# Will this change to a Trainium2 kernel pass its check?

The kernel runs 3 model parts in a row (gptneo, yuan, nllbd) on the 8 cores of one Trainium2 chip. It is written with Tile and Bass and kept as a source tree under src/, which a build step joins into one file. The check builds it, runs it in the instruction-level simulator with the race detector on, and compares the outputs with a reference. The source before the change passes.

## The change

~~~diff
--- a/src/common/vectors.py
+++ b/src/common/vectors.py
@@ -3,6 +3,7 @@
          "nllbd_g_c": (64, 8), "nllbd_b_c": (72, 8), "nllbd_g_m": (80, 8), "nllbd_b_m": (88, 8)}
 BIASES = {"gptneo_b_up": (0, 8), "nllbd_b_up": (8, 4), "nllbd_b_q": (12, 1), "nllbd_b_k": (13, 1), "nllbd_b_v": (14, 1),
           "nllbd_b_cq": (15, 1), "nllbd_b_ck": (16, 1), "nllbd_b_cv": (17, 1)}
+ROWS = {v: at - 8 for v, (at, _) in BIASES.items() if at >= 8}
 EARLY = ("gptneo_g_m", "gptneo_b_m", "gptneo_b_up")
 EARLY_GAINS, EARLY_BIASES = 32, 8
 def place(arena):
--- a/src/nllbd/claim.py
+++ b/src/nllbd/claim.py
@@ -1,4 +1,4 @@
-ON_DVE = ("n_stat", "n_xn", "n_h", "n_q", "n_p", "n_pt", "n_mt", "n_hid", "n_part", "n_ys", "n_out0", "n_out1")
+ON_DVE = ("n_stat", "n_xn", "n_h", "n_q", "n_p", "n_pt", "n_mt", "n_hid", "n_part", "n_ys", "n_out0", "n_out1", "n_t", "n_qkv")
 ON_ACT = ("n_e", "n_xn", "n_h", "n_hid", "n_part")
 def run(k):
     for n in ON_DVE:
--- a/src/nllbd/config.py
+++ b/src/nllbd/config.py
@@ -6,9 +6,9 @@
 TURN_BANKS = (2, 3)
 MEM_BANKS = (4, 5, 6)
 CK_BANK, CV_BANK = 7, 4
-QKV_BANKS = (4, 5, 6)
+PRODUCT_BANK = 6
 SELF_BANK, SELF_TURN, SELF_MIX = 7, 2, 3
-CQ_BANK, CROSS_BANKS, CROSS_TURN, CROSS_MIX = 6, (4, 5), (2, 3), 7
+CROSS_BANKS, CROSS_TURN, CROSS_MIX = (4, 5), (2, 3), 7
 ON_DVE = 5
 WARM_BANK = 7
 UP_BANKS, DOWN_BANKS, SUM_BANK = (4, 5), (6, 7), 4
--- a/src/nllbd/cross.py
+++ b/src/nllbd/cross.py
@@ -1,19 +1,15 @@
-from src.common import soft, warm
-from src.nllbd import mixing
-from src.nllbd.config import CQ_BANK, CROSS_BANKS, CROSS_MIX, CROSS_TURN, MEM_TILES, TILES
-from src.nllbd.self_in import query
-def run(k, tiles, landed):
-    nc, pe, h = k.nc, k.pe, k.sb("n_h")
-    out = k.bank(CQ_BANK)[:, 0:128]
-    pe.wait(landed)
-    for t in range(TILES):
-        pe.wait(tiles[t])
-        m = nc.tensor.matmul(out=out, lhsT=k.sb("n_wcq")[:, t, :], rhs=h[:, t, :], start=t == 0, stop=t == TILES - 1)
-    q = query(k, out, "nllbd_b_cq", pe.mark(m))
-    pe.wait(q)
+from src.common import evac, soft, turn, warm
+from src.nllbd import mixing, raw
+from src.nllbd.config import CROSS_BANKS, CROSS_MIX, CROSS_TURN, MEM_TILES, PRODUCT_BANK, TURN_BANKS
+def run(k, tiles, minus, root):
+    nc, pe, rows = k.nc, k.pe, k.sb("n_qkv")
+    out = k.bank(PRODUCT_BANK)[:, 0:128]
+    pe.wait(raw.applied(k, rows[:, 0:128], out, 384, 128, raw.products(k, tiles, ("cq",), out, None), minus, root))
+    q = turn.blocks(k, TURN_BANKS[0], [rows[:, 0:128]])
+    pe.wait(evac.copy(k, k.dve, k.sb("n_q")[:], k.half(TURN_BANKS[0])[:, 0:128], q))
     s = [k.bank(b)[:, 0:384] for b in CROSS_BANKS]
     ready = [pe.mark(nc.tensor.matmul(out=s[i], lhsT=k.sb("n_q")[:], rhs=k.sb("n_ck")[:, i, :], start=True, stop=True)) for i in range(2)]
-    warm.run(k, CQ_BANK, 10)
+    warm.run(k, PRODUCT_BANK, 10)
     e, p, cv = k.sb("n_e"), k.sb("n_p"), k.sb("n_cv")
     ready = soft.rows(k, s, [e[:, i, :] for i in range(2)], [p[:, i, :] for i in range(2)], k.sb("n_stat")[:, 24:28], ready)
     groups = [([p[:, i, a * 128:a * 128 + 128] for a in range(MEM_TILES)], [cv[:, a, i, :] for a in range(MEM_TILES)]) for i in range(2)]
--- a/src/nllbd/loads.py
+++ b/src/nllbd/loads.py
@@ -13,17 +13,18 @@
 def memory(k, after):
     k.sp.wait(*after)
     _whole(k, "n_mem", "mem", MEM_TILES)
-    _tiled(k, ("ck", "cv"))
+    _tiled(k, ("q", "k", "v", "ck", "cv"))
 def self_weights(k, after):
-    qkv = _tiled(k, ("q", "k", "v"), after)
+    k.sp.wait(*after)
     line = _line(k, "n_bo", "o")
     _whole(k, "n_wo", "w_o", TILES)
-    return qkv, line
+    _tiled(k, ("cq",))
+    return line
 def cross_weights(k, after):
-    q, = _tiled(k, ("cq",), after)
+    k.sp.wait(*after)
     line = _line(k, "n_bco", "co")
     _whole(k, "n_wco", "w_co", TILES)
-    return q, line
+    return line
 def mlp_weights(k, after):
     up = k.stream.load("n_up", k.ins["nllbd_w_up"].rearrange("(p k) n -> p k n", k=TILES), after=after)
     return up, _whole(k, "n_down", "w_down", HIDDEN)
--- a/src/nllbd/memory.py
+++ b/src/nllbd/memory.py
@@ -1,7 +1,7 @@
 from src.common import evac, turn
 from src.common.vectors import bias
 from src.common.kinds import FN, OP
-from src.nllbd.config import CK_BANK, CV_BANK, MEM_BANKS, MEM_TILES, TILES
+from src.nllbd.config import CK_BANK, CV_BANK, MEM_BANKS, MEM_TILES, SCALE, TILES
 def turned(k):
     mem, memt, points = k.sb("n_mem"), k.sb("n_memt"), []
     for a in range(MEM_TILES):
@@ -22,9 +22,10 @@
     p = k.pe.mark(m)
     ck, b = k.sb("n_ck"), bias(k, "nllbd_b_ck")
     k.dve.wait(p)
-    k.dve.mark(nc.vector.tensor_scalar(out=ck[0:64, 0, :], in0=out[0:64], scalar1=b[0:64], scalar2=None, op0=OP.add))
+    k.dve.mark(nc.vector.tensor_scalar(out=ck[0:64, 0, :], in0=out[0:64], scalar1=b[0:64], scalar2=SCALE, op0=OP.add, op1=OP.mult))
     k.act.wait(p)
-    k.act.mark(nc.scalar.activation(out=ck[64:128, 1, :], in_=out[64:128], func=FN.Identity, bias=b[64:128], scale=1.0))
+    k.act.wait(k.act.mark(nc.scalar.mul(out=k.sb("n_bck")[64:128], in_=b[64:128], mul=SCALE)))
+    k.act.mark(nc.scalar.activation(out=ck[64:128, 1, :], in_=out[64:128], func=FN.Identity, bias=k.sb("n_bck")[64:128], scale=SCALE))
     out = k.bank(CV_BANK)[:, 0:384].rearrange("p (a f) -> p a f", a=MEM_TILES)
     for a in range(MEM_TILES):
         for t in range(TILES):
--- a/src/nllbd/plan.py
+++ b/src/nllbd/plan.py
@@ -7,6 +7,7 @@
                ("n_kp", [128, 2, 128], BF), ("n_vp", [128, 2, 128], BF))
     arena.plan("flow", 0, ("n_xn", [128, 1024], BF), ("n_h", [128, 8, 128], BF), ("n_q", [128, 128], BF), ("n_e", [128, 2, 384], F32), ("n_p", [128, 2, 384], BF),
                ("n_pt", [128, 6, 128], BF), ("n_mt", [128, 128], BF), ("n_hid", [128, 4, 128], BF), ("n_part", [128, 8, 128], BF), ("n_ys", [128, 128], BF),
-               ("n_out0", [128, 512], BF), ("n_out1", [128, 512], BF), ("n_y1", [128, 2048], BF), ("n_stat", [128, 32], F32))
+               ("n_out0", [128, 512], BF), ("n_out1", [128, 512], BF), ("n_y1", [128, 2048], BF), ("n_stat", [128, 32], F32), ("n_shift", [128, 16], F32),
+               ("n_gw", [128, 512], F32), ("n_bw", [128, 512], F32), ("n_t", [128, 384], F32), ("n_qkv", [128, 384], BF), ("n_bck", [128, 1], F32))
     arena.plan("mail", 16 * KB, ("mixa", [128, 8, 128], BF), ("mixc", [128, 8, 128], BF), ("parts1", [128, 8, 128], BF), ("y2", [128, 8, 128], BF))
 
--- /dev/null
+++ b/src/nllbd/raw.py
@@ -0,0 +1,64 @@
+from src.common import evac, norm, turn, warm
+from src.common.consts import EPS
+from src.common.kinds import FN, OP
+from src.common.vectors import GAINS, ROWS, gain
+from src.nllbd.config import TILES, TURN_BANKS, WARM_BANK
+from src.nllbd.residual import banks
+HALF = TILES // 2
+def constants(k, which, names, at, bank):
+    nc, pe, n = k.nc, k.pe, 128 * len(names)
+    out = k.bank(bank)
+    for dest, vector in (("n_gw", "nllbd_g_" + which), ("n_bw", "nllbd_b_" + which)):
+        col, _ = GAINS[vector]
+        for j, name in enumerate(names):
+            w, part = k.sb("n_w" + name), out[:, j * 128:j * 128 + 128]
+            for t in range(TILES):
+                v = k.sb("gains_b")[:, col + t:col + t + 1].broadcast_to([128, 128])
+                m = nc.tensor.matmul(out=part, lhsT=v, rhs=w[:, t, :], start=j == t == 0, stop=False, skip_group_check=True)
+            if dest == "n_bw" and name != "v":
+                row = ROWS["nllbd_b_" + name]
+                pick = k.sb("ident")[0:10, row:row + 1].broadcast_to([10, 128])
+                m = nc.tensor.matmul(out=part, lhsT=pick, rhs=k.sb("bias_rows1")[:], start=False, stop=False, skip_group_check=True)
+        p = evac.copy(k, k.dve, k.sb(dest)[:, at:at + n], out[:, 0:n], pe.mark(m))
+        pe.wait(p)
+def shift_by(k, rows, ready):
+    nc, dve, stat = k.nc, k.dve, k.sb("n_shift")
+    for i, piece in enumerate(rows):
+        dve.wait(ready)
+        p = dve.mark(nc.vector.bn_stats(out=stat[:, 4 + 6 * i:10 + 6 * i], in_=piece))
+    dve.wait(p)
+    dve.wait(dve.mark(nc.vector.bn_aggr(out=stat[:, 0:2], in_=stat[:, 4:4 + 6 * len(rows)])))
+    return dve.mark(nc.vector.tensor_scalar(out=stat[:, 2:3], in0=stat[:, 0:1], scalar1=-1.0, scalar2=None, op0=OP.mult))
+def turned(k, which, ready, shifted, warmth):
+    nc, act, dve = k.nc, k.act, k.dve
+    x, xb, h, stat, shift = banks(k), k.sb("n_xn"), k.sb("n_h"), k.sb("n_stat"), k.sb("n_shift")
+    halves = [xb[:, 0:512], xb[:, 512:1024]]
+    dve.wait(ready[0], shifted)
+    first = dve.mark(nc.vector.tensor_scalar(out=halves[0], in0=x[0], scalar1=shift[:, 0:1], scalar2=None, op0=OP.subtract))
+    act.wait(ready[1], shifted)
+    second = act.mark(nc.scalar.activation(out=halves[1], in_=x[1], func=FN.Identity, bias=shift[:, 2:3], scale=1.0))
+    warm.run(k, WARM_BANK, warmth)
+    k.pe.wait(first, second)
+    low = turn.blocks(k, TURN_BANKS[0], [xb[:, t::TILES] for t in range(HALF)])
+    high = turn.blocks(k, TURN_BANKS[1], [xb[:, t::TILES] for t in range(HALF, TILES)])
+    p = norm.moments(k, halves, stat, [first, second])
+    dve.wait(p)
+    minus = dve.mark(nc.vector.tensor_scalar(out=stat[:, 3:4], in0=stat[:, 0:1], scalar1=-1.0, scalar2=None, op0=OP.mult))
+    g = gain(k, "nllbd_g_" + which)
+    tiles = turn.scaled_dve(k, TURN_BANKS[0], h, g[:, 0:HALF], None, low) + turn.scaled_act(k, TURN_BANKS[1], h[:, HALF:TILES, :], g[:, HALF:TILES], None, high)
+    return tiles, minus, norm.inverse_root(k, stat[:, 2:3], stat[:, 1:2], EPS["nllbd"], p)
+def products(k, tiles, names, out, landed):
+    for j, name in enumerate(names):
+        k.pe.wait(landed)
+        for t in range(TILES):
+            k.pe.wait(tiles[t])
+            m = k.nc.tensor.matmul(out=out[:, j * 128:j * 128 + 128], lhsT=k.sb("n_h")[:, t, :], rhs=k.sb("n_w" + name)[:, t, :],
+                                   start=j == t == 0, stop=t == TILES - 1, skip_group_check=True)
+    return k.pe.mark(m)
+def applied(k, out, product, at, n, ready, minus, root):
+    nc, dve, stat, t = k.nc, k.dve, k.sb("n_stat"), k.sb("n_t")[:, 0:n]
+    dve.wait(ready, minus)
+    p = dve.mark(nc.vector.scalar_tensor_tensor(out=t, in0=k.sb("n_gw")[:, at:at + n], scalar=stat[:, 3:4], in1=product, op0=OP.mult, op1=OP.add))
+    dve.wait(p, root)
+    return dve.mark(nc.vector.scalar_tensor_tensor(out=out, in0=t, scalar=stat[:, 2:3], in1=k.sb("n_bw")[:, at:at + n], op0=OP.mult, op1=OP.add))
+
--- a/src/nllbd/self_in.py
+++ b/src/nllbd/self_in.py
@@ -1,30 +1,23 @@
-from src.common.vectors import bias
+from src.common import evac, turn
 from src.common.kinds import FN, OP
-from src.nllbd.config import QKV_BANKS, SCALE, TILES
-def query(k, source, name, ready):
-    k.dve.wait(ready)
-    return k.dve.mark(k.nc.vector.tensor_scalar(out=k.sb("n_q")[:], in0=source, scalar1=bias(k, name), scalar2=SCALE, op0=OP.add, op1=OP.mult))
-def run(k, tiles, landed):
-    nc, pe, act, h = k.nc, k.pe, k.act, k.sb("n_h")
-    banks = [k.bank(b)[:, 0:128] for b in QKV_BANKS]
-    done = []
-    for i, n in enumerate("qkv"):
-        w = k.sb("n_w" + n)
-        pe.wait(landed[i])
-        for t in range(TILES):
-            pe.wait(tiles[t])
-            a, b = (h, w) if n == "v" else (w, h)
-            m = nc.tensor.matmul(out=banks[i], lhsT=a[:, t, :], rhs=b[:, t, :], start=t == 0, stop=t == TILES - 1)
-        done.append(pe.mark(m))
-    q = query(k, banks[0], "nllbd_b_q", done[0])
-    act.wait(done[1])
-    k.dve.wait(done[1])
-    b, kp = bias(k, "nllbd_b_k"), k.sb("n_kp")
-    kp = (act.mark(nc.scalar.activation(out=kp[0:64, 0, :], in_=banks[1][0:64], func=FN.Identity, bias=b[0:64], scale=1.0)),
-          k.dve.mark(nc.vector.tensor_scalar(out=kp[64:128, 1, :], in0=banks[1][64:128], scalar1=b[64:128], scalar2=None, op0=OP.add)))
-    k.dve.wait(done[2])
+from src.nllbd import raw
+from src.nllbd.config import PRODUCT_BANK, SCALE, TURN_BANKS
+NAMES = ("q", "k", "v")
+def run(k, tiles, minus, root):
+    nc, rows, kp, vp = k.nc, k.sb("n_qkv"), k.sb("n_kp"), k.sb("n_vp")
+    out = k.bank(PRODUCT_BANK)[:, 0:384]
+    p = raw.applied(k, rows[:], out, 0, 384, raw.products(k, tiles, NAMES, out, None), minus, root)
+    k.pe.wait(p)
+    q = turn.blocks(k, TURN_BANKS[0], [rows[:, 0:128]])
+    key = turn.blocks(k, TURN_BANKS[1], [rows[:, 128:256]])
+    source = k.half(TURN_BANKS[1])[:, 0:128]
+    k.act.wait(key)
+    k0 = k.act.mark(nc.scalar.activation(out=kp[0:64, 0, :], in_=source[0:64], func=FN.Copy, scale=SCALE))
+    q = evac.copy(k, k.dve, k.sb("n_q")[:], k.half(TURN_BANKS[0])[:, 0:128], q)
+    k.dve.wait(key)
+    k1 = k.dve.mark(nc.vector.tensor_scalar(out=kp[64:128, 1, :], in0=source[64:128], scalar1=SCALE, scalar2=None, op0=OP.mult))
+    k.pool.wait(p)
     for i in range(2):
-        own = slice(i * 64, i * 64 + 64)
-        vp = k.dve.mark(nc.vector.tensor_copy(out=k.sb("n_vp")[:, i, own], in_=banks[2][:, own]))
-    return q, kp, vp
+        v = k.pool.mark(nc.gpsimd.tensor_copy(out=vp[:, i, i * 64:i * 64 + 64], in_=rows[:, 256 + i * 64:320 + i * 64]))
+    return q, (k0, k1), v
 
--- a/src/nllbd/self_mix.py
+++ b/src/nllbd/self_mix.py
@@ -1,6 +1,6 @@
 from src.common import soft, warm
 from src.nllbd import mixing
-from src.nllbd.config import QKV_BANKS, SELF_BANK, SELF_MIX, SELF_TURN
+from src.nllbd.config import PRODUCT_BANK, SELF_BANK, SELF_MIX, SELF_TURN
 def mask(k):
     k.nc.tensor.matmul(out=k.bank(SELF_BANK)[:, 0:256], lhsT=k.sb("ident")[:], rhs=k.sb("mask")[:], start=True, stop=False)
 def run(k, q, kp, vp):
@@ -8,7 +8,7 @@
     k.pe.wait(q, *kp)
     m = k.nc.tensor.matmul(out=s, lhsT=k.sb("n_q")[:], rhs=k.sb("n_kp")[:].rearrange("p h r -> p (h r)"), start=False, stop=True)
     point = k.pe.mark(m)
-    warm.run(k, QKV_BANKS[0], 10)
+    warm.run(k, PRODUCT_BANK, 10)
     pr = [p[:, i, 0:128] for i in range(2)]
     ready = soft.rows(k, [s[:, i * 128:i * 128 + 128] for i in range(2)], [e[:, i, 0:128] for i in range(2)], pr, k.sb("n_stat")[:, 24:28], [point],
                       s.rearrange("p (h r) -> p h r", h=2))
--- a/src/schedule.py
+++ b/src/schedule.py
@@ -3,8 +3,8 @@
 from src.common.kernel import Kernel
 from src.gptneo import down, loads as g_loads, norm as g_norm, plan as g_plan, reduce, up
 from src.gptneo.config import TURN_BANKS
-from src.nllbd.config import CQ_BANK, UP_BANKS, WARM_BANK
-from src.nllbd import claim, cross, finish, loads as n_loads, memory, mlp, plan as n_plan, residual, rows, self_in, self_mix
+from src.nllbd.config import PRODUCT_BANK, UP_BANKS, WARM_BANK
+from src.nllbd import claim, cross, finish, loads as n_loads, memory, mlp, plan as n_plan, raw, residual, rows, self_in, self_mix
 from src.yuan import keys, loads as y_loads, norm as y_norm, out, plan as y_plan, project, rope, scores, soften, values
 from src.yuan.config import AHEAD, CHUNKS, EARLY
 def shards(cols, rows, vec):
@@ -74,26 +74,29 @@
     with k.stage("yuan_out"):
         claim.run(k)
         out.run(k)
+        residual.begin(k)
+        shifted = raw.shift_by(k, [k.sb("y0")[:, c * 512:c * 512 + 512] for c in range(2)], None)
+        raw.constants(k, "a", self_in.NAMES, 0, PRODUCT_BANK)
         memory_turned = memory.turned(k)
-        residual.begin(k)
-        memory.projected(k, memory_turned)
     x.gather(k.arena.peek("y1")[:], k.arena.peek("y_ys")[:])
     with k.stage("nllbd_self"):
         ready = residual.add_first(k)
-        qkv, line = n_loads.self_weights(k, ready[:1])
-        tiles = rows.normed(k, residual.banks(k), "a", ready, 26)
+        line = n_loads.self_weights(k, ready[:1])
         self_mix.mask(k)
-        self_mix.run(k, *self_in.run(k, tiles, qkv))
+        self_mix.run(k, *self_in.run(k, *raw.turned(k, "a", ready, shifted, 10)))
         residual.add_bias(k, "n_bo", line)
-        warm.run(k, WARM_BANK, 36)
     x.gather(k.arena.peek("mixa")[:], k.arena.peek("n_mt")[:])
+    with k.stage("nllbd_memory"):
+        memory.projected(k, memory_turned)
+        raw.constants(k, "c", ("cq",), 384, PRODUCT_BANK)
+        warm.run(k, PRODUCT_BANK, 8)
     with k.stage("nllbd_cross"):
         come, ready = residual.add_projected(k, "mixa", "n_wo")
-        q, line = n_loads.cross_weights(k, (come,))
-        tiles = rows.normed(k, residual.banks(k), "c", ready)
-        cross.run(k, tiles, q)
+        line = n_loads.cross_weights(k, (come,))
+        shifted = raw.shift_by(k, residual.banks(k)[:1], ready[0])
+        cross.run(k, *raw.turned(k, "c", ready, shifted, 8))
         residual.add_bias(k, "n_bco", line)
-        warm.run(k, CQ_BANK, 24)
+        warm.run(k, PRODUCT_BANK, 24)
     nc.sync.dma_start(out=outs[0][:, :], in_=k.arena.peek("y0")[:])
     x.gather(k.arena.peek("mixc")[:], k.arena.peek("n_mt")[:])
     with k.stage("yuan_rows"):
~~~

## Review

The change reorders NLLB-decoder work, adds src/nllbd/raw.py and new tiles in the flow arena. The first question is how src/schedule.py orders the stages, loads and gathers around the changed lines.

~~~text
$ cat -n src/schedule.py | sed -n '1,80p'
1	from src.common import consts, vectors, warm
2	from src.common.exchange import Exchange
3	from src.common.kernel import Kernel
4	from src.gptneo import down, loads as g_loads, norm as g_norm, plan as g_plan, reduce, up
5	from src.gptneo.config import TURN_BANKS
6	from src.nllbd.config import CQ_BANK, UP_BANKS, WARM_BANK
7	from src.nllbd import claim, cross, finish, loads as n_loads, memory, mlp, plan as n_plan, residual, rows, self_in, self_mix
8	from src.yuan import keys, loads as y_loads, norm as y_norm, out, plan as y_plan, project, rope, scores, soften, values
9	from src.yuan.config import AHEAD, CHUNKS, EARLY
10	def shards(cols, rows, vec):
11	    heads = (None, cols[1], None, None)
12	    return {**g_loads.shards(cols, rows, vec), **y_loads.shards(cols, heads), **n_loads.shards(cols, rows, vec)}
13	def run(tc, ins, outs, stack):
14	    k = Kernel(tc, ins, outs, stack)
15	    nc = tc.nc
16	    consts.place(k.arena)
17	    vectors.place(k.arena)
18	    g_plan.place(k.arena)
19	    y_plan.place(k.arena)
20	    n_plan.place(k.arena)
21	    x = Exchange(k, stack, ["parts0", "y0", "mix", "y1", "mixa", "mixc", "parts1", "y2"], 8)
22	    with k.stage("gptneo"):
23	        landed = g_loads.inputs(k)
24	        ups, downs = g_loads.weights(k)
25	        small = vectors.load_early(k)
26	        ident = consts.make(k)
27	        late = vectors.load_late(k)
28	        k.table("exp")
29	        spread = vectors.spread_early(k, small, ident, TURN_BANKS[1])
30	        h = g_norm.run(k, landed, spread, ident)
31	        k.table("gelu")
32	        hid, up_read = up.run(k, h, ups)
33	        key_loads = [y_loads.cache(k, "k", c, (up_read,)) for c in range(AHEAD)]
34	        y_loads.weights(k)
35	        k.table("exp")
36	        vectors.spread_late(k, late, TURN_BANKS[0])
37	        down.run(k, hid, downs)
38	    x.swap_rows(k.arena.peek("parts0")[:], k.arena.peek("g_part")[:])
39	    free, turned = {}, []
40	    with k.stage("yuan_keys"):
41	        landed = key_loads + [y_loads.cache(k, "k", c, ()) for c in range(AHEAD, CHUNKS)]
42	        for c in range(EARLY):
43	            turned.append(keys.turn_chunk(k, c, landed[c], free))
44	    with k.stage("gptneo_sum"):
45	        reduce.run(k)
46	    x.gather_rows(k.arena.peek("y0")[:], k.arena.peek("g_ys")[:])
47	    with k.stage("yuan"):
48	        for c in range(EARLY, AHEAD):
49	            turned.append(keys.turn_chunk(k, c, landed[c], free))
50	        warm.run(k, WARM_BANK, 48)
51	        tiles, root = y_norm.run(k)
52	        qk, v, projected = project.run(k, tiles, root)
53	        turned.append(keys.turn_chunk(k, AHEAD, landed[AHEAD], free))
54	        qt, new = rope.run(k, qk)
55	        k.pool.wait(projected)
56	        memory.clear(k)
57	        emptied, kept = [], []
58	        for c in range(CHUNKS):
59	            if len(turned) < CHUNKS:
60	                turned.append(keys.turn_chunk(k, len(turned), landed[len(turned)], free))
61	            scored = scores.chunk(k, c, turned[c][0], qt, emptied, kept)
62	        landed = [y_loads.cache(k, "v", c, (turned[c][1],)) for c in range(CHUNKS)]
63	        normed, diag = soften.rows(k, kept[-1], new)
64	        weights = soften.columns(k, normed)
65	        values.begin(k, v, diag)
66	        for c in range(CHUNKS):
67	            mixed = values.chunk(k, c, landed[c], weights)
68	            if c % values.HALF == values.HALF - 1:
69	                values.finish(k, c // values.HALF, mixed)
70	        y_loads.out_weights(k, mixed)
71	        n_loads.memory(k, (projected, scored, kept[-1]))
72	        warm.run(k, WARM_BANK, 44)
73	    x.gather(k.arena.peek("mix")[:], k.arena.peek("y_mt")[:].rearrange("e h t -> e (h t)"))
74	    with k.stage("yuan_out"):
75	        claim.run(k)
76	        out.run(k)
77	        memory_turned = memory.turned(k)
78	        residual.begin(k)
79	        memory.projected(k, memory_turned)
80	    x.gather(k.arena.peek("y1")[:], k.arena.peek("y_ys")[:])
~~~

Lines 71 to 80 of src/schedule.py show n_loads.memory issued before the mix gather, then claim, out and memory work. Which tiles does each arena plan place, and at which offsets, in the whole of src?

~~~text
$ grep -rnE 'arena\.plan|\(\"[a-z0-9_]+\", \[128|KB' src
src/gptneo/plan.py:3:    arena.plan("flow", 0, ("g_up", [128, 16, 1024], BF), ("g_down", [128, 8, 2048], BF))
src/gptneo/plan.py:4:    arena.plan("work", 0, ("g_x", [128, 2048], BF), ("g_xn", [128, 2048], BF), ("g_h", [128, 16, 128], BF))
src/gptneo/plan.py:5:    arena.plan("work", 12 * 1024, ("g_stat", [128, 28], F32))
src/gptneo/plan.py:6:    arena.plan("work", 4 * 1024, ("g_part", [128, 2048], BF), ("g_hid", [128, 8, 128], BF))
src/gptneo/plan.py:7:    arena.plan("work", 12 * 1024, ("g_ys", [16, 2048], BF))
src/gptneo/plan.py:8:    arena.plan("mail", 0, ("parts0", [128, 2048], BF), ("y0", [128, 2048], BF))
src/nllbd/plan.py:2:KB = 1024
src/nllbd/plan.py:4:    arena.plan("keys", 0, *((f"n_w{n}", [128, 8, 128], BF) for n in ("q", "k", "v", "cq", "ck", "cv")), ("n_wo", [128, 8, 1024], BF),
src/nllbd/plan.py:5:               ("n_wco", [128, 8, 1024], BF), ("n_up", [128, 8, 512], BF), ("n_down", [128, 4, 1024], BF), ("n_bo", [1, 1024], BF), ("n_bco", [1, 1024], BF))
src/nllbd/plan.py:6:    arena.plan("near", 0, ("n_mem", [128, 3, 1024], BF), ("n_memt", [128, 8, 384], BF), ("n_ck", [128, 2, 384], BF), ("n_cv", [128, 3, 2, 128], BF),
src/nllbd/plan.py:7:               ("n_kp", [128, 2, 128], BF), ("n_vp", [128, 2, 128], BF))
src/nllbd/plan.py:8:    arena.plan("flow", 0, ("n_xn", [128, 1024], BF), ("n_h", [128, 8, 128], BF), ("n_q", [128, 128], BF), ("n_e", [128, 2, 384], F32), ("n_p", [128, 2, 384], BF),
src/nllbd/plan.py:9:               ("n_pt", [128, 6, 128], BF), ("n_mt", [128, 128], BF), ("n_hid", [128, 4, 128], BF), ("n_part", [128, 8, 128], BF), ("n_ys", [128, 128], BF),
src/nllbd/plan.py:10:               ("n_out0", [128, 512], BF), ("n_out1", [128, 512], BF), ("n_y1", [128, 2048], BF), ("n_stat", [128, 32], F32))
src/nllbd/plan.py:11:    arena.plan("mail", 16 * KB, ("mixa", [128, 8, 128], BF), ("mixc", [128, 8, 128], BF), ("parts1", [128, 8, 128], BF), ("y2", [128, 8, 128], BF))
src/common/arena.py:3:KB = 1024
src/common/arena.py:5:    "flow": 64 * KB,
src/common/arena.py:6:    "keys": 64 * KB,
src/common/arena.py:7:    "near": 32 * KB,
src/common/arena.py:8:    "mail": 24 * KB,
src/common/arena.py:9:    "work": 16 * KB,
src/common/arena.py:10:    "fixed": 7 * KB,
src/common/arena.py:15:        hold = stack.enter_context(nc.sbuf_tensor("arena", [128, sum(REGIONS.values())], mybir.dt.uint8))
src/common/consts.py:6:    arena.plan("fixed", 0, ("ident_f", [128, 128], F32), ("ident", [128, 128], BF), ("eighth", [128, 128], BF), ("fold_f", [128, 2 * SPAN], F32), ("fold", [128, 2 * SPAN], BF), ("blocks", [128, RUN], F32),
src/common/consts.py:7:               ("mask", [128, 256], BF), ("ones", [1, 128], BF), ("slots_f", [128, 16], F32), ("slots", [128, 16], BF), ("eps", [128, 2], F32), ("pad", [128, 2], F32))
src/common/vectors.py:9:    arena.plan("fixed", 2336, ("gains_b", [128, 96], BF), ("gains", [128, 96], F32), ("bias_rows0", [8, 128], BF), ("bias_rows1", [10, 128], BF),
src/common/vectors.py:10:               ("biases", [128, 18], F32), ("turn_row", [1, 128], BF), ("turn", [128, 128], F32), ("g_bd", [4, 512], BF), ("n_bd", [1, 128], BF))
src/yuan/plan.py:3:KB = 1024
src/yuan/plan.py:5:    arena.plan("flow", 0, *((f"y_kv{c}", [128, BLOCKS, 128], BF) for c in range(CHUNKS)))
src/yuan/plan.py:6:    arena.plan("keys", 0, ("y_kt", [128, CHUNKS * BLOCKS, 128], BF))
src/yuan/plan.py:7:    arena.plan("keys", 44 * KB, ("y_pn", [128, RUN, PACK, 2, SPAN], BF))
src/yuan/plan.py:8:    arena.plan("near", 0, *((f"y_w{n}", [128, 16, 256], BF) for n in "qkvo"))
src/yuan/plan.py:9:    arena.plan("near", 16 * KB, ("y_blk", [128, PACK, 2, RUN, GROUPS], BF))
src/yuan/plan.py:10:    arena.plan("work", 0, ("y_h", [128, 16, 128], BF), ("y_qk", [128, 4, 2, 64], F32), ("y_t1", [128, 4, 2, 64], F32), ("y_t2", [128, 4, 2, 64], F32),
src/yuan/plan.py:11:               ("y_rot", [128, 4, 2, 64], BF), ("y_qt", [128, 128, 2], BF), ("y_dg", [128, 2, 128], BF), ("y_pe", [128, RUN, 2, SPAN], F32),
src/yuan/plan.py:12:               ("y_mt", [128, 2, 128], BF), ("y_vnew", [128, 2, 128], BF), ("y_ys", [128, 256], BF))
src/yuan/plan.py:13:    arena.plan("work", 0, ("y_high", [128, RUN, GROUPS, PACK], BF), ("y_low", [128, RUN, GROUPS, PACK], BF))
src/yuan/plan.py:14:    arena.plan("near", 0, ("y_own0", [128, BLOCKS, PACK, 2], F32), ("y_own1", [128, BLOCKS, PACK, 2], F32), ("y_sum", [128, BLOCKS, PACK], F32))
src/yuan/plan.py:15:    arena.plan("work", 6 * KB, ("y_sq1", [128, 1024], BF), ("y_sq2", [128, 1024], BF))
src/yuan/plan.py:16:    arena.plan("fixed", 7 * KB - 64, ("y_stat", [128, 16], F32))
(41 lines in all)
~~~

Those lines show y_kv0 on and the NLLB flow tiles both placed from offset 0 of flow. Hazards: n_shift, n_gw, n_bw and n_bck over y_kv; n_wq, n_wk, n_wv and n_wcq loads over y_kt; PRODUCT_BANK 6 reuse. How do the arena and its peek and plan functions place tiles, and does the arena impose any wait when tiles overlap?

~~~text
$ cat -n src/common/arena.py | sed -n '1,60p'
1	from concourse import mybir
2	from src.common.kinds import BF, F32
3	KB = 1024
4	REGIONS = {
5	    "flow": 64 * KB,
6	    "keys": 64 * KB,
7	    "near": 32 * KB,
8	    "mail": 24 * KB,
9	    "work": 16 * KB,
10	    "fixed": 7 * KB,
11	}
12	WIDTH = {BF: 2, F32: 4}
13	class Arena:
14	    def __init__(self, nc, stack):
15	        hold = stack.enter_context(nc.sbuf_tensor("arena", [128, sum(REGIONS.values())], mybir.dt.uint8))
16	        self.nc, self.start, self.tensors, self.used = nc, {}, {}, set()
17	        at = nc.lookup_mloc(hold).addr
18	        assert at % 32 == 0
19	        for region, size in REGIONS.items():
20	            self.start[region], at = at, at + size
21	    def plan(self, region, at, *rows):
22	        for name, shape, dtype in rows:
23	            size = WIDTH[dtype]
24	            for n in shape[1:]:
25	                size *= n
26	            size = -(-size // 32) * 32
27	            assert at + size <= REGIONS[region], f"{name} ends at {at + size} of {region}"
28	            self.tensors[name] = self.nc.alloc_sbuf_tensor_at(name, shape, dtype, offset=self.start[region] + at)
29	            at += size
30	    def peek(self, name):
31	        return self.tensors[name]
32	    def __getitem__(self, name):
33	        self.used.add(name)
34	        return self.tensors[name]
~~~

The kernel class decides how stages work. What does stage do in src/common/kernel.py?

~~~text
$ cat -n src/common/kernel.py | sed -n '1,80p'
1	from contextlib import contextmanager
2	from src.common.arena import Arena
3	from src.common.banks import Banks
4	from src.common.lane import Lane
5	from src.common.stream import Stream
6	class Kernel:
7	    def __init__(self, tc, ins, outs, stack):
8	        nc = tc.nc
9	        self.tc, self.nc, self.ins, self.outs = tc, nc, ins, outs
10	        self.arena, self.banks = Arena(nc, stack), Banks(nc)
11	        self.sb, self.bank, self.half = self.arena.__getitem__, self.banks.floats, self.banks.halves
12	        self.pe, self.act = Lane(tc, "pe", nc.tensor), Lane(tc, "act", nc.scalar)
13	        self.dve, self.pool = Lane(tc, "dve", nc.vector), Lane(tc, "pool", nc.gpsimd)
14	        self.sp = Lane(tc, "sp", nc.sync)
15	        self.lanes = [self.pe, self.act, self.dve, self.pool, self.sp]
16	        self.section, self.done = 0, None
17	        self.stream = Stream(self)
18	        self.tables = {"exp": "natural_log_exp_and_others", "gelu": "gelu_apprx_tanh_and_others"}
19	    def lists(self, point, *tensors):
20	        self.done.setdefault((point.sem, point.value), []).extend(t[:] for t in tensors)
21	    def ends(self, point, *names):
22	        self.named.update(names)
23	        self.lists(point, *(self.arena.peek(n) for n in names))
24	    def set_apart(self):
25	        if (self.dve.sem, self.dve.count) in self.done:
26	            self.dve.mark(self.nc.vector.memset(self.sb("pad")[:, 0:1], 0.0))
27	        if (self.act.sem, self.act.count) in self.done:
28	            self.act.mark(self.nc.scalar.copy(out=self.sb("pad")[:, 1:2], in_=self.sb("eps")[:, 0:1]))
29	    def table(self, which):
30	        self.nc.scalar.preload_act_table_set(self.tables[which])
31	    @contextmanager
32	    def stage(self, name):
33	        self.section += 1
34	        self.done, self.named = {}, set()
35	        for lane in self.lanes:
36	            lane.restart(self.section)
37	        self.stream.restart()
38	        self.arena.used.clear()
39	        self.banks.used.clear()
40	        with self.tc.tile_critical(name=name, done=self.done):
41	            yield
42	            self.set_apart()
43	            last = [(lane.sem, lane.count) for lane in self.lanes if lane.count]
44	            used = [self.arena.peek(n) for n in sorted(self.arena.used - self.named)] + [self.banks.banks[i] for i in sorted(self.banks.used)]
45	            for key in last:
46	                self.done.setdefault(key, []).extend(t[:] for t in used)
~~~

Kernel lines 31 to 46 restart each lane per stage and list used tiles and banks against final counts. The change moves q, k, v loads to memory and cq to self_weights and drops their landing points. What do _tiled, _whole and _line in src/nllbd/loads.py wait on and return?

~~~text
$ cat -n src/nllbd/loads.py | sed -n '1,40p'
1	from src.nllbd.config import HIDDEN, MEM_TILES, TILES
2	def shards(cols, rows, vec):
3	    out = {"nllbd_w_" + n: cols for n in ("q", "k", "v", "cq", "ck", "cv", "up")}
4	    out.update({"nllbd_b_" + n: vec for n in ("q", "k", "v", "cq", "ck", "cv", "up", "down")})
5	    return {**out, "nllbd_w_down": rows}
6	def _tiled(k, names, after=()):
7	    return [k.stream.load("n_w" + n, k.ins["nllbd_w_" + n].rearrange("(p k) n -> p k n", k=TILES), after=after) for n in names]
8	def _line(k, name, v):
9	    return k.stream.load(name, k.ins["nllbd_b_" + v].rearrange("(a n) -> a n", a=1))
10	def _whole(k, name, v, n):
11	    w = k.ins["nllbd_" + v].rearrange("(k p) n -> p k n", p=128)
12	    return [k.stream.load(name, w[:, t, :], lambda x: x[:, t, :]) for t in range(n)]
13	def memory(k, after):
14	    k.sp.wait(*after)
15	    _whole(k, "n_mem", "mem", MEM_TILES)
16	    _tiled(k, ("ck", "cv"))
17	def self_weights(k, after):
18	    qkv = _tiled(k, ("q", "k", "v"), after)
19	    line = _line(k, "n_bo", "o")
20	    _whole(k, "n_wo", "w_o", TILES)
21	    return qkv, line
22	def cross_weights(k, after):
23	    q, = _tiled(k, ("cq",), after)
24	    line = _line(k, "n_bco", "co")
25	    _whole(k, "n_wco", "w_co", TILES)
26	    return q, line
27	def mlp_weights(k, after):
28	    up = k.stream.load("n_up", k.ins["nllbd_w_up"].rearrange("(p k) n -> p k n", k=TILES), after=after)
29	    return up, _whole(k, "n_down", "w_down", HIDDEN)
~~~

raw.turned calls norm.moments and norm.inverse_root on n_stat with columns 0 to 3 shared. Which columns of stat do these functions write, on which engine, in src/common/norm.py?

~~~text
$ grep -rnE . src/common/norm.py
1:from src.common.kinds import FN, OP
2:def moments(k, pieces, stat, ready):
3:    nc, dve = k.nc, k.dve
4:    raw = stat[:, 4:4 + 6 * len(pieces)]
5:    for i, (piece, point) in enumerate(zip(pieces, ready)):
6:        dve.wait(point)
7:        p = dve.mark(nc.vector.bn_stats(out=raw[:, 6 * i:6 * i + 6], in_=piece))
8:    dve.wait(p)
9:    return dve.mark(nc.vector.bn_aggr(out=stat[:, 0:2], in_=raw))
10:def inverse_root(k, out, value, eps, ready, scale=1.0):
11:    nc, act = k.nc, k.act
12:    act.wait(ready)
13:    p = act.mark(nc.scalar.activation(out=out, in_=value, func=FN.Ln, bias=k.sb("eps")[:, eps:eps + 1], scale=scale))
14:    act.wait(p)
15:    return act.mark(nc.scalar.activation(out=out, in_=out, func=FN.Exp, scale=-0.5))
16:def centred(k, out, x, stat, ready):
17:    k.dve.wait(ready)
18:    return k.dve.mark(k.nc.vector.tensor_scalar(out=out, in0=x, scalar1=stat[:, 0:1], scalar2=stat[:, 2:3], op0=OP.subtract, op1=OP.mult))
19:def centred_halves(k, outs, pieces, stat, ready, eps):
20:    nc, act, dve = k.nc, k.act, k.dve
21:    root = inverse_root(k, stat[:, 2:3], stat[:, 1:2], eps, ready)
22:    dve.wait(ready)
23:    minus = dve.mark(nc.vector.tensor_scalar(out=stat[:, 3:4], in0=stat[:, 0:1], scalar1=-1.0, scalar2=None, op0=OP.mult))
24:    first = centred(k, outs[0], pieces[0], stat, root)
25:    act.wait(root, minus)
26:    act.wait(act.mark(nc.scalar.activation(out=stat[:, 3:4], in_=stat[:, 3:4], func=FN.Copy, scale=stat[:, 2:3])))
27:    return first, act.mark(nc.scalar.activation(out=outs[1], in_=pieces[1], func=FN.Identity, bias=stat[:, 3:4], scale=stat[:, 2:3]))
~~~

constants waits its PSUM copies and turned waits its shifts. In the diff mask, SELF_BANK 7, now stands before raw.turned, which warms WARM_BANK 7. What do the lines of src/common/warm.py write?

~~~text
$ grep -rnE . src/common/warm.py
1:def run(k, bank, n):
2:    for _ in range(n):
3:        m = k.nc.tensor.matmul(out=k.bank(bank)[:, 0:256], lhsT=k.sb("ident")[:], rhs=k.sb("mask")[:], start=True, stop=True, skip_group_check=True)
4:    k.pe.mark(m)
~~~

The same hazard needs the accumulate flags. Which columns of SELF_BANK does src/nllbd/self_mix.py write with start and stop, and what reads them?

~~~text
$ cat -n src/nllbd/self_mix.py | sed -n '1,30p'
1	from src.common import soft, warm
2	from src.nllbd import mixing
3	from src.nllbd.config import QKV_BANKS, SELF_BANK, SELF_MIX, SELF_TURN
4	def mask(k):
5	    k.nc.tensor.matmul(out=k.bank(SELF_BANK)[:, 0:256], lhsT=k.sb("ident")[:], rhs=k.sb("mask")[:], start=True, stop=False)
6	def run(k, q, kp, vp):
7	    s, e, p = k.bank(SELF_BANK)[:, 0:256], k.sb("n_e"), k.sb("n_p")
8	    k.pe.wait(q, *kp)
9	    m = k.nc.tensor.matmul(out=s, lhsT=k.sb("n_q")[:], rhs=k.sb("n_kp")[:].rearrange("p h r -> p (h r)"), start=False, stop=True)
10	    point = k.pe.mark(m)
11	    warm.run(k, QKV_BANKS[0], 10)
12	    pr = [p[:, i, 0:128] for i in range(2)]
13	    ready = soft.rows(k, [s[:, i * 128:i * 128 + 128] for i in range(2)], [e[:, i, 0:128] for i in range(2)], pr, k.sb("n_stat")[:, 24:28], [point],
14	                      s.rearrange("p (h r) -> p h r", h=2))
15	    values = [k.sb("n_vp")[:, i, :] for i in range(2)]
16	    return mixing.run(k, [(pr, values)], ready, [vp], (SELF_TURN,), SELF_MIX, "nllbd_b_v")
~~~

warm.py multiplies ident by mask into columns 0 to 255, the same product and range as the mask in bank 7, so its value survives; but warm has stop=True and skip_group_check. What do the docs say on accumulate groups, start and stop and on tile_critical done?

~~~text
$ grep -rnE 'skip_group_check|tile_critical|accumulation group|start=True' docs
(library or docs, not printed)
~~~

The grep pointed to docs/trainium-docs/memories/02-psum.md line 169: one open group per bank and quadrant, checked. Does a skipped warm with stop=True close the mask's group, or leave it open for the score?

~~~text
$ cat -n docs/trainium-docs/memories/02-psum.md | sed -n '164,175p'
(library or docs, not printed)
~~~

Lines 166 to 173 of the PSUM page say a skipped matmul takes no part in the group check, so the mask's group likely stays open. The same grep pointed to docs/trainium-docs/programming-models/02-tile.md line 118 on section waits. What do sections with done order at entry and exit?

~~~text
$ cat -n docs/trainium-docs/programming-models/02-tile.md | sed -n '116,166p'
(library or docs, not printed)
~~~

Line 154 of the Tile page says that, with done=, accesses to tensors that alloc_sbuf_tensor_at placed on shared bytes under different names are ordered at a section's edges like overlapping accesses to one tensor. Removed names may linger. Where in src are CQ_BANK, QKV_BANKS, OUT_BANK, query and broadcast_to still used?

~~~text
$ grep -rnE 'broadcast_to|QKV_BANKS|CQ_BANK|OUT_BANK|import query|SELF_BANK =|n_w[a-z\"]|^y_kt|y_kt' src
src/gptneo/reduce.py:7:        row = k.sb("ident")[0:4, q:q + 1].broadcast_to([4, ROWS])
src/nllbd/self_in.py:3:from src.nllbd.config import QKV_BANKS, SCALE, TILES
src/nllbd/self_in.py:9:    banks = [k.bank(b)[:, 0:128] for b in QKV_BANKS]
src/nllbd/self_in.py:12:        w = k.sb("n_w" + n)
src/nllbd/self_mix.py:3:from src.nllbd.config import QKV_BANKS, SELF_BANK, SELF_MIX, SELF_TURN
src/nllbd/self_mix.py:11:    warm.run(k, QKV_BANKS[0], 10)
src/nllbd/cross.py:3:from src.nllbd.config import CQ_BANK, CROSS_BANKS, CROSS_MIX, CROSS_TURN, MEM_TILES, TILES
src/nllbd/cross.py:4:from src.nllbd.self_in import query
src/nllbd/cross.py:7:    out = k.bank(CQ_BANK)[:, 0:128]
src/nllbd/cross.py:11:        m = nc.tensor.matmul(out=out, lhsT=k.sb("n_wcq")[:, t, :], rhs=h[:, t, :], start=t == 0, stop=t == TILES - 1)
src/nllbd/cross.py:16:    warm.run(k, CQ_BANK, 10)
src/nllbd/config.py:9:QKV_BANKS = (4, 5, 6)
src/nllbd/config.py:11:CQ_BANK, CROSS_BANKS, CROSS_TURN, CROSS_MIX = 6, (4, 5), (2, 3), 7
src/nllbd/plan.py:4:    arena.plan("keys", 0, *((f"n_w{n}", [128, 8, 128], BF) for n in ("q", "k", "v", "cq", "ck", "cv")), ("n_wo", [128, 8, 1024], BF),
src/nllbd/plan.py:5:               ("n_wco", [128, 8, 1024], BF), ("n_up", [128, 8, 512], BF), ("n_down", [128, 4, 1024], BF), ("n_bo", [1, 1024], BF), ("n_bco", [1, 1024], BF))
src/nllbd/memory.py:21:        m = nc.tensor.matmul(out=out, lhsT=k.sb("n_wck")[:, t, :], rhs=memt[:, t, :], start=t == 0, stop=t == TILES - 1)
src/nllbd/memory.py:31:            m = nc.tensor.matmul(out=out[:, a, :], lhsT=memt[:, t, a * 128:a * 128 + 128], rhs=k.sb("n_wcv")[:, t, :],
src/nllbd/loads.py:7:    return [k.stream.load("n_w" + n, k.ins["nllbd_w_" + n].rearrange("(p k) n -> p k n", k=TILES), after=after) for n in names]
src/nllbd/loads.py:20:    _whole(k, "n_wo", "w_o", TILES)
src/nllbd/loads.py:25:    _whole(k, "n_wco", "w_co", TILES)
src/schedule.py:6:from src.nllbd.config import CQ_BANK, UP_BANKS, WARM_BANK
src/schedule.py:91:        come, ready = residual.add_projected(k, "mixa", "n_wo")
src/schedule.py:96:        warm.run(k, CQ_BANK, 24)
src/schedule.py:102:        come, ready = residual.add_projected(k, "mixc", "n_wco")
src/yuan/config.py:17:OUT_BANK = 2
src/yuan/rope.py:7:    cos, sin = (angle[:, a:a + 64].unsqueeze(1).unsqueeze(1).broadcast_to([128, 4, 2, 64]) for a in (0, 64))
src/yuan/plan.py:6:    arena.plan("keys", 0, ("y_kt", [128, CHUNKS * BLOCKS, 128], BF))
src/yuan/soften.py:28:        each = e[:, :, i, :].unsqueeze(2).broadcast_to([128, RUN, PACK, SPAN])
src/yuan/soften.py:45:                own = k.sb("blocks")[:].rearrange("p (b h) -> p b h", h=2)[:, :, i].unsqueeze(2).unsqueeze(3).broadcast_to([128, PACK, 8, half])
src/yuan/scores.py:4:    nc, dve, pool, kt, qt = k.nc, k.dve, k.pool, k.sb("y_kt"), k.sb("y_qt")
src/yuan/scores.py:14:    mine = k.sb("blocks")[:].unsqueeze(1).broadcast_to([128, BLOCKS, RUN])
src/yuan/out.py:2:from src.yuan.config import OUT_BANK
src/yuan/out.py:4:    nc, mix, wo, out = k.nc, k.sb("mix"), k.sb("y_wo"), k.bank(OUT_BANK)[:, 0:256]
src/yuan/keys.py:6:    kv, kt = k.sb(f"y_kv{c}"), k.sb("y_kt")
src/yuan/keys.py:18:            k.ends(read, "y_kt")
~~~

OUT_BANK is 2; CQ_BANK and QKV_BANKS occur just in lines that the diff replaces. src/yuan/scores.py and common/soft.py were not opened. The remaining question is whether the mask in bank 7 survives the warm matmuls, and whether the kernel passes.

## Verdict

1. The change multiplies shifted, unnormalised rows and applies mean and root afterwards; q, k, v and cq loads move earlier and CK/CV work moves to nllbd_memory.
2. Memory: plan.py puts n_shift, n_gw, n_bw, n_t, n_qkv and n_bck after n_stat in flow, over y_kv bytes. Each gets its own offset; the arena places all of them by alloc_sbuf_tensor_at under different names, and for such aliases the Tile page (line 154) states an order at the edges of a section with done=.
3. Loads: n_wq, n_wk and n_wv overlay y_kt in the section where it is read. SP waits projected, scored and kept[-1], as for n_wck. scores.py was not read. Their readers lie in later sections, as does the reader of n_wcq.
4. Banks: constants waits on PE for each bank 6 copy; OUT_BANK is 2. PE waits for the DVE result before q goes to bank 2, and for all tiles before bank 3.
5. Statistics: moments, minus, inverse_root and applied use n_stat columns 0 to 15 with waits on each producer; soft gets 24 to 27.
6. Scaling: SCALE moves from q to kp and ck, including their biases; b_v stays in mixing.
7. Heaviest risk: mask now precedes warm on bank 7. Warm writes the same ident by mask product to columns 0 to 255, so the value survives. Per the PSUM page a skipped matmul is outside the group check; likely the mask's group stays open for the score. This remains the open point.

Forecast: passes.

## The check

~~~text
tile_stack_gptneo_yuan_nllbd.py: 49 modules, 1175 lines
Relative error of output 0 in the simulator: 2.825e-03
Relative error of output 1 in the simulator: 4.173e-03
Relative error of output 2 in the simulator: 6.424e-03
1 passed
~~~

## What the pass rests on

The result shows that the changed kernel passes, so bank 7 kept usable scores although warm follows the mask. Which values do the ident, eighth and mask tiles of src/common/consts.py hold, so that warm writes the mask itself and not other values?

~~~text
$ grep -rnE . src/common/consts.py
1:from src.common.kinds import AX, BF, F32, OP
2:from src.yuan.config import RUN, SPAN
3:LOW = -2.0 ** 100
4:EPS = {"nllbd": 0, "gptneo": 0, "yuan": 1}
5:def place(arena):
6:    arena.plan("fixed", 0, ("ident_f", [128, 128], F32), ("ident", [128, 128], BF), ("eighth", [128, 128], BF), ("fold_f", [128, 2 * SPAN], F32), ("fold", [128, 2 * SPAN], BF), ("blocks", [128, RUN], F32),
7:               ("mask", [128, 256], BF), ("ones", [1, 128], BF), ("slots_f", [128, 16], F32), ("slots", [128, 16], BF), ("eps", [128, 2], F32), ("pad", [128, 2], F32))
8:def make(k):
9:    nc, pool, dve = k.nc, k.pool, k.dve
10:    ident_f, mask = k.sb("ident_f"), k.sb("mask")
11:    p = pool.mark(nc.gpsimd.memset(ident_f[:], 0.0))
12:    pool.wait(p)
13:    square = pool.mark(nc.gpsimd.affine_select(out=ident_f[:], in_=ident_f[:], pattern=[[-1, 128]], compare_op=OP.not_equal,
14:                                               fill=1.0, base=0, channel_multiplier=1))
15:    dve.mark(nc.vector.memset(k.sb("ones")[:], 1.0))
16:    dve.mark(nc.vector.memset(k.sb("eps")[:, 0:1], 1e-5))
17:    dve.mark(nc.vector.memset(k.sb("eps")[:, 1:2], 1e-6))
18:    dve.wait(square)
19:    dve.mark(nc.vector.tensor_copy(out=k.sb("ident")[:], in_=ident_f[:]))
20:    folds = ident_f[:].rearrange("p (b j) -> p j b", j=2 * SPAN)
21:    dve.mark(nc.vector.tensor_reduce(out=k.sb("fold_f")[:], in_=folds, axis=AX.X, op=OP.add))
22:    owned = ident_f[:].rearrange("p (q j) -> p q j", j=SPAN)
23:    dve.wait(dve.mark(nc.vector.tensor_reduce(out=k.sb("blocks")[:], in_=owned, axis=AX.X, op=OP.add)))
24:    dve.mark(nc.vector.tensor_copy(out=k.sb("fold")[:], in_=k.sb("fold_f")[:]))
25:    rows = ident_f[:].rearrange("p (r t) -> p t r", t=16)
26:    dve.wait(dve.mark(nc.vector.tensor_reduce(out=k.sb("slots_f")[:], in_=rows, axis=AX.X, op=OP.add)))
27:    dve.mark(nc.vector.tensor_copy(out=k.sb("slots")[:], in_=k.sb("slots_f")[:]))
28:    ready = dve.mark(nc.vector.tensor_scalar(out=k.sb("eighth")[:], in0=ident_f[:], scalar1=0.125, scalar2=None, op0=OP.mult))
29:    p = pool.mark(nc.gpsimd.memset(mask[:], 0.0))
30:    pool.wait(p)
31:    pool.mark(nc.gpsimd.affine_select(out=mask[:], in_=mask[:], pattern=[[0, 2], [-1, 128]], compare_op=OP.is_ge,
32:                                      fill=LOW, base=0, channel_multiplier=1))
33:    return ready
~~~

The score sum in bank 7 goes through soft.rows. Does src/common/soft.py subtract a maximum, or does a lost mask pass straight to the exponential?

~~~text
$ grep -rnE . src/common/soft.py
1:from src.common.kinds import AX, FN, OP
2:def rows(k, scores, e, out, stat, ready, shared=None):
3:    nc, act, dve = k.nc, k.act, k.dve
4:    points, tops = [], []
5:    dve.wait(ready[0])
6:    if shared is not None:
7:        tops = [dve.mark(nc.vector.tensor_reduce(out=stat[:, 0:2], in_=shared, axis=AX.X, op=OP.max, negate=True))] * 2
8:    for i in range(2 - len(tops)):
9:        dve.wait(ready[i])
10:        tops.append(dve.mark(nc.vector.tensor_reduce(out=stat[:, i:i + 1], in_=scores[i], axis=AX.X, op=OP.max, negate=True)))
11:    for i in range(2):
12:        act.wait(tops[i])
13:        total = stat[:, 2 + i:3 + i]
14:        p = act.mark(nc.scalar.activation(out=e[i], in_=scores[i], func=FN.Exp, bias=stat[:, i:i + 1], scale=1.0, accum_out=total))
15:        dve.wait(p)
16:        dve.wait(dve.mark(nc.vector.reciprocal(out=total, in_=total)))
17:        points.append(dve.mark(nc.vector.tensor_scalar(out=out[i], in0=e[i], scalar1=total, scalar2=None, op0=OP.mult)))
18:    return points
~~~

LOW is minus 2 to the power 100; mask holds LOW or 0, ident is the identity, and soft.rows subtracts the row maximum and has no mask of its own. The question is whether the changed kernel still matches the reference when warm writes another small product into bank 7.

The mask is placed in SELF_BANK 7 ahead of raw.turned, whose warm.run overwrites columns 0 to 255 of the same bank with start=True. The change is safe as warm multiplies ident by mask, so bank 7 again holds the mask before q times kp is added. With a broadcast ident column as rhs, bank 7 holds 1 in row 0 and 0 in the other rows, which softmax ignores. Self attention then sees later tokens, PE order is unchanged, and the kernel should fail with wrong values.

~~~diff
--- a/src/common/warm.py
+++ b/src/common/warm.py
@@ -1,5 +1,5 @@
 def run(k, bank, n):
     for _ in range(n):
-        m = k.nc.tensor.matmul(out=k.bank(bank)[:, 0:256], lhsT=k.sb("ident")[:], rhs=k.sb("mask")[:], start=True, stop=True, skip_group_check=True)
+        m = k.nc.tensor.matmul(out=k.bank(bank)[:, 0:256], lhsT=k.sb("ident")[:], rhs=k.sb("ident")[:, 0:1].broadcast_to([128, 256]), start=True, stop=True, skip_group_check=True)
     k.pe.mark(m)
 
~~~

Wrong values are likely: output 2 should miss the reference, as self attention has lost its causal mask. No race and no deadlock are expected; outputs 0 and 1 likely stay within tolerance.

~~~text
tile_stack_gptneo_yuan_nllbd.py: 49 modules, 1175 lines
Relative error of output 0 in the simulator: 2.825e-03
Relative error of output 1 in the simulator: 4.173e-03
Relative error of output 2 in the simulator: 3.947e-01
E   AssertionError: relative error 3.947332e-01 > 2e-2 in output 2
E   assert 0.39473324130924214 < 0.02
1 failed
~~~

## Why

In src/schedule.py the change puts self_mix.mask ahead of raw.turned, whose warm.run writes WARM_BANK 7, the same bank as SELF_BANK. The mask values remain because src/common/warm.py multiplies ident by mask into columns 0 to 255 with start=True, the same product that mask writes, and the score is then added with start=False. With a broadcast ident column as rhs instead, output 2 failed with relative error 0.395 against 6.424e-03 before. That patch altered each warm.run call, so the run does not isolate the one in raw.turned. In these runs output 2 held where the last product written to columns 0 to 255 of bank 7 before the self-attention score was ident times mask, and failed where it was another product.

Read before the verdict: src/schedule.py:1-80, src/common/arena.py:1-60, src/common/kernel.py:1-80, src/nllbd/loads.py:1-40, src/nllbd/self_mix.py:1-30, docs/trainium-docs/memories/02-psum.md:164-175, docs/trainium-docs/programming-models/02-tile.md:116-166.
